# Will this change to a Trainium2 kernel pass its check?

The kernel runs 3 model parts in a row (bertb, ebf, cerebras) on the 8 cores of one Trainium2 chip. It is written with Tile and Bass and kept as a source tree under src/, which a build step joins into one file. The check builds it, runs it in the instruction-level simulator with the race detector on, and compares the outputs with a reference. The source before the change passes.

## The change

~~~diff
--- a/src/bertb/config.py
+++ b/src/bertb/config.py
@@ -4,7 +4,7 @@
 A_TOKENS, B_TOKENS = 512, 768
 A, B = 64, 96
 GROUP = {"A": 4, "B": 6}
-PARTS = (("A", 384, 2), ("B", 0, 3))
+PARTS = (("B", 0, 3), ("A", 384, 2))
 SHARD = ("core_a", "core_b")
 def shard_spec():
     by_head = (None, SHARD)
--- a/src/bertb/ffn.py
+++ b/src/bertb/ffn.py
@@ -5,23 +5,22 @@
 from src.common.types import AF, P
 from src.common.views import tile_of
 M = FF // P
-def up(ctx):
+OWN = {"A": A, "B": B}
+def up(ctx, part):
     nc, mem = ctx.nc, ctx.mem
-    cols, ring = ctx.share["b.cols"], Ring(mem, range(8))
+    cols, ring = ctx.share["b.cols"], Ring(mem, (2, 3, 6, 7))
     for m in range(M):
-        ps = ring.next(P, A + B)
-        accumulate(nc, ps[:], ((tile_of(mem["b.wup"][:, k, :], m, M), mem["b.x1T"][:, k, :]) for k in range(KT)))
-        last = nc.scalar.activation(mem["b.hid"][:, m, :], ps[:], AF.Gelu_apprx_tanh, bias=cols.col("up", m), scale=1.0)
-    return last
+        ps = ring.next(P, OWN[part])
+        accumulate(nc, ps[:], ((tile_of(mem["b.wup"][:, k, :], m, M), mem[f"b.x1T{part}"][:, k, :]) for k in range(KT)))
+        nc.scalar.activation(mem[f"b.hid{part}"][:, m, :], ps[:], AF.Gelu_apprx_tanh, bias=cols.col("up", m), scale=1.0)
 def down(ctx, part):
-    nc, mem = ctx.nc, ctx.mem
-    first, n = (0, B) if part == "B" else (B, A)
+    nc, mem, n = ctx.nc, ctx.mem, OWN[part]
     r, small = mem[f"b.r{part}"], mem[f"b.small{part}"]
-    ps = mem.bank(0 if part == "B" else 2, (n, D))
+    ps = mem.bank(0, (n, D))
     for a, size in chunks(D, 512):
-        terms = [(mem["b.hid"][:, k, first : first + n], mem["b.wdown"][:, k, a : a + size]) for k in range(M)]
+        terms = [(mem[f"b.hid{part}"][:, k, :], mem["b.wdown"][:, k, a : a + size]) for k in range(M)]
         accumulate(nc, ps[:, a : a + size], [*terms, (ctx.consts.ones[0:1, :n], mem["b.rows"][:, 1, a : a + size])])
     evac.add(nc, r[:], ps[:], r[:])
-    norms.stats(ctx, r[:], small)
+    norms.stats(ctx, r[:], small, "pool")
     norms.apply(ctx, r[:], small, (mem[f"b.y{part}"][:],), mem["b.gm"], mem["b.bm"], r[:])
 
--- a/src/bertb/plan.py
+++ b/src/bertb/plan.py
@@ -21,8 +21,6 @@
         Buf("b.wo", (8, D), "b.in", "b.mix"),
         Buf("b.wup", (KT, FF), "b.in", "b.up"),
         Buf("b.wdown", (FF // 128, D), "b.in", "b.down"),
-        Buf("b.hid", (FF // 128, A + B), "b.up", "b.down"),
-        Buf("b.x1T", (KT, A + B), "b.mix", "b.up"),
         *(Buf(f"b.{n}", (D,), "b.in", "b.mix", parts=B) for n in ("ga", "ba")),
         *(Buf(f"b.{n}", (D,), "b.in", "b.down", parts=B) for n in ("gm", "bm")),
     ]
@@ -33,6 +31,8 @@
             Buf(f"b.own{part}", (D,), "b.in", "b.mix", parts=own),
             Buf(f"b.r{part}", (D,), "b.mix", "b.down", F32, parts=own),
             Buf(f"b.h{part}", (D,), "b.mix", "b.up", parts=own),
+            Buf(f"b.x1T{part}", (KT, own), "b.mix", "b.up"),
+            Buf(f"b.hid{part}", (FF // 128, own), "b.up", "b.down"),
             Buf(f"b.y{part}", (D,), "b.down", "e.merge", parts=own),
             Buf(f"b.small{part}", (16,), "b.mix", "b.down", F32, parts=own),
         ]
--- a/src/bertb/proj.py
+++ b/src/bertb/proj.py
@@ -10,7 +10,7 @@
     nc, mem = ctx.nc, ctx.mem
     n = B if part == "B" else A
     got, own, r, h, small = (mem[f"b.{k}{part}"] for k in ("got", "own", "r", "h", "small"))
-    ps = mem.bank(0 if part == "A" else 2, (n, D))
+    ps = mem.bank(0, (n, D))
     for a, size in chunks(D, 512):
         terms = [(ctx.consts.ones[0:1, :n], mem["b.rows"][:, 0, a : a + size])]
         for slot, parts in ((0, P), (1, 64)):
@@ -18,9 +18,8 @@
             terms += [(mine[g], mem["b.wo"][:parts, slot * 4 + g, a : a + size]) for g in range(4)]
         last = accumulate(nc, ps[:, a : a + size], terms)
     evac.add(nc, r[:], ps[:], own[:])
-    norms.stats(ctx, r[:], small)
+    norms.stats(ctx, r[:], small, "act" if part == "B" else "pool")
     norms.apply(ctx, r[:], small, (h[:], r[:]), mem["b.ga"], mem["b.ba"], r[:])
-    first = 0 if part == "B" else B
-    to_features(ctx, Ring(mem, (4 if part == "A" else 5,)), h[:], mem["b.x1T"][:, :, first : first + n], "act")
+    to_features(ctx, Ring(mem, (4 if part == "A" else 5,)), h[:], mem[f"b.x1T{part}"][:], "act")
     return last
 
--- a/src/bertb/qkv.py
+++ b/src/bertb/qkv.py
@@ -34,7 +34,7 @@
                 out = mem["b.kT"][base : base + 64, 2 * slot + base // 64, start : start + n]
                 evac.add_bias(ctx.nc, "act", out, ps[base : base + 64], cols.col(f"k{slot}", 0, 64, base))
     own = HALF * (ctx.pid % 2)
-    for start, n in ((384, 256), (0, 384)):
+    for start, n in ((0, 384), (384, 256)):
         for slot, parts in ((0, P), (1, 64)):
             ps = _project(ctx, acc, "q", slot, parts, xT[:, :, bass.ds(own + start, n)])
             for base in range(0, parts, 64):
--- a/src/common/consts.py
+++ b/src/common/consts.py
@@ -2,7 +2,7 @@
 from src.common.types import ALU, EPS, F32, P
 def buffers(first, last):
     return [Buf("k.ident", (P,), first, last), Buf("k.ones", (P,), first, last),
-            Buf("k.eps", (1,), first, last, F32), Buf("k.zeros", (4,), first, last)]
+            Buf("k.power", (1,), first, last, F32), Buf("k.eps", (1,), first, last, F32), Buf("k.zeros", (4,), first, last)]
 class Consts:
     def __init__(self, ctx):
         nc, mem = ctx.nc, ctx.mem
@@ -10,7 +10,8 @@
         nc.gpsimd.memset(self.ident[:], 0.0)
         nc.gpsimd.affine_select(out=self.ident[:], in_=self.ident[:], compare_op=ALU.not_equal, fill=1.0, base=0, pattern=[[-1, P]], channel_multiplier=1)
         nc.vector.memset(self.ones[:], 1.0)
-        self.eps, self.zeros = mem["k.eps"], mem["k.zeros"]
+        self.eps, self.zeros, self.power = mem["k.eps"], mem["k.zeros"], mem["k.power"]
+        nc.vector.memset(self.power[:], -0.5)
         nc.vector.memset(self.eps[:], EPS)
         nc.vector.memset(self.zeros[:], 0.0)
 
--- a/src/common/norms.py
+++ b/src/common/norms.py
@@ -1,7 +1,7 @@
 from src.common.order import follow
 from src.common.types import AF, ALU
 CHUNK = 384
-def stats(ctx, x, small):
+def stats(ctx, x, small, root="act"):
     nc, n = ctx.nc, x.shape[0]
     width = x.shape[1]
     pieces = -(-width // CHUNK)
@@ -9,9 +9,13 @@
     for c in range(pieces):
         nc.vector.bn_stats(out=raw[:, c, :], in_=x[:, c * CHUNK : min(width, (c + 1) * CHUNK)])
     nc.vector.bn_aggr(out=small[:n, 0:2], in_=raw)
-    inverse_root(ctx, small[:n, 1:2])
-def inverse_root(ctx, var):
+    inverse_root(ctx, small[:n, 1:2], root)
+def inverse_root(ctx, var, root="act"):
     nc, n = ctx.nc, var.shape[0]
+    if root == "pool":
+        nc.gpsimd.tensor_tensor(out=var, in0=var, in1=ctx.consts.eps[:n, :], op=ALU.add)
+        nc.gpsimd.tensor_tensor(out=var, in0=var, in1=ctx.consts.power[:n, :], op=ALU.pow)
+        return
     nc.scalar.activation(var, var, AF.Ln, bias=ctx.consts.eps[:n, :], scale=1.0)
     nc.scalar.activation(var, var, AF.Exp, scale=-0.5)
 def tables(ctx, after=None):
--- a/src/ebf/consts.py
+++ b/src/ebf/consts.py
@@ -6,6 +6,9 @@
     nc.gpsimd.affine_select(out=flip[:], in_=flip[:], compare_op=ALU.not_equal, fill=1.0, base=1 - TILE, pattern=[[1, TILE]], channel_multiplier=1)
     nc.gpsimd.memset(mask[:], 0.0)
     nc.gpsimd.memset(mask[:, HALO : HALO + T], 1.0)
+def edges_of_gathered(ctx):
+    ctx.nc.gpsimd.memset(ctx.mem["e.xh"][:, 0], 0.0)
+    ctx.nc.gpsimd.memset(ctx.mem["e.xh"][:, 9], 0.0)
 def diagonals(ctx):
     nc, cols, diag = ctx.nc, ctx.share["t.cols"], ctx.mem["e.diag"]
     for i in range(cols.n):
--- a/src/ebf/norm.py
+++ b/src/ebf/norm.py
@@ -10,9 +10,7 @@
 def gather(ctx, y):
     nc, mem = ctx.nc, ctx.mem
     small, xn, xnT, xh = mem["e.small"], mem["e.xn"], mem["e.xnT"], mem["e.xh"]
-    nc.gpsimd.memset(xh[:, 0], 0.0)
-    nc.gpsimd.memset(xh[:, 9], 0.0)
-    norms.stats(ctx, y[:], small)
+    norms.stats(ctx, y[:], small, "pool")
     norms.center(ctx, y[:], small, xn[:])
     to_features(ctx, Ring(mem, (4,)), xn[:], xnT[:].rearrange("p k (u m) -> p k u m", m=GROUP), "dve", true_order)
     exchange.all_gather(ctx, xh[:, 1:9], xnT[:], "R p k t -> S p R k t")
--- a/src/ebf/plan.py
+++ b/src/ebf/plan.py
@@ -8,8 +8,8 @@
         Buf("e.raw", (112,), "b.in", "b.mix"),
         Buf("e.cols", (112,), "b.in", "e.down", F32),
         Buf("t.raw", (120,), "b.in", "b.mix"),
-        Buf("t.cols", (120,), "b.in", "b.up", F32),
-        Buf("e.diag", ((TAPS + MERGE_TAPS) * m, 128), "b.up", "e.merge"),
+        Buf("t.cols", (120,), "b.in", "e.in", F32),
+        Buf("e.diag", ((TAPS + MERGE_TAPS) * m, 128), "e.x", "e.merge"),
         Buf("e.flip", (TILE,), "b.in", "e.att"),
         Buf("e.mask", (WIN + 8 * OWN,), "b.in", "e.merge"),
         Buf("e.bias", (HEADS, TILES, T), "b.mix", "e.att", parts=TILE),
@@ -25,7 +25,7 @@
         Buf("e.wmdown", (MUP // 128, D), "e.qkv", "e.down"),
         Buf("e.xn", (D,), "b.down", "e.x", parts=OWN),
         Buf("e.xnT", (KT, OWN), "b.down", "e.in"),
-        Buf("e.xh", (10, KT, OWN), "b.down", "e.in"),
+        Buf("e.xh", (10, KT, OWN), "b.mix", "e.in"),
         Buf("e.edge", (KT, 8), "e.x", "e.x"),
         Buf("e.ha", (KT, T), "e.x", "e.att"),
         Buf("e.hq", (KT, 8 * Q), "e.x", "e.qkv"),
--- a/src/schedule.py
+++ b/src/schedule.py
@@ -33,20 +33,23 @@
     stage(ctx)
     b_att.run(ctx)
     stage(ctx)
-    for part in "AB":
+    for part in "BA":
         b_proj.send(ctx, part)
     for name in ("e.cols", "t.cols", "c.cols"):
         ctx.share[name].convert(ctx)
     e_consts.early(ctx)
-    b_proj.run(ctx, "A")
+    e_consts.edges_of_gathered(ctx)
+    stage(ctx)
     landed = b_proj.run(ctx, "B")
     e_loads.w_in(ctx, 0, landed)
     e_loads.attention(ctx, landed)
-    norms.tables(ctx, b_ffn.up(ctx))
-    e_consts.diagonals(ctx)
+    b_ffn.up(ctx, "B")
+    b_proj.run(ctx, "A")
+    b_ffn.down(ctx, "B")
+    stage(ctx)
+    e_norm.gather(ctx, ctx.mem["b.yB"])
     e_loads.output(ctx, None)
-    b_ffn.down(ctx, "B")
-    e_norm.gather(ctx, ctx.mem["b.yB"])
+    b_ffn.up(ctx, "A")
     b_ffn.down(ctx, "A")
     stage(ctx)
 def ebf(ctx):
@@ -55,6 +58,7 @@
     e_qkv.prepare(ctx)
     e_loads.merge(ctx, landed)
     e_norm.all_tokens(ctx)
+    e_consts.diagonals(ctx)
     e_local.expand(ctx, 1)
     e_local.center(ctx)
     last = e_local.expand(ctx, 0)
~~~

## Review

The diff moves calls in src/schedule.py, adds stage(ctx) calls, moves lifetime bounds in src/ebf/plan.py and splits b.hid and b.x1T by part in src/bertb/plan.py. This look reads the first 80 lines of src/schedule.py, to ask what stands around the changed order of the b part.

~~~text
$ cat -n src/schedule.py | sed -n '1,80p'
1	from contextlib import ExitStack
2	from src.bertb import attention as b_att, ffn as b_ffn, loads as b_loads, output as b_out, plan as b_plan, proj as b_proj, qkv as b_qkv
3	from src.cerebras import attention as c_att, ffn as c_ffn, loads as c_loads, norm as c_norm, pick as c_pick, plan as c_plan, proj as c_proj, qkv as c_qkv
4	from src.common import consts, norms
5	from src.common.arena import Arena
6	from src.common.context import Ctx
7	from src.common.order import stage
8	from src.common.stream import Stream
9	from src.ebf import attention as e_att, consts as e_consts, ffn as e_ffn, loads as e_loads, local as e_local, merge as e_merge, norm as e_norm, plan as e_plan, qkv as e_qkv
10	STAGES = (*b_plan.STAGES, *e_plan.STAGES, *c_plan.STAGES)
11	def buffers():
12	    return [*consts.buffers(STAGES[0], STAGES[-1]), *b_plan.buffers(), *e_plan.buffers(), *c_plan.buffers()]
13	def run(tc, ins, outs):
14	    with ExitStack() as stack:
15	        mem = Arena(tc, stack, buffers(), STAGES)
16	        ctx = Ctx(tc, {k: v[:] for k, v in ins.items()}, [o[:] for o in outs], mem, tc.nc.partition_id())
17	        ctx.stream = Stream(ctx)
18	        ctx.consts = consts.Consts(ctx)
19	        bert(ctx)
20	        ebf(ctx)
21	        cerebras(ctx)
22	def bert(ctx):
23	    b_loads.first(ctx)
24	    b_qkv.prepare(ctx)
25	    b_loads.second(ctx)
26	    e_loads.vectors(ctx)
27	    c_loads.vectors(ctx)
28	    b_loads.third(ctx)
29	    ctx.share["b.cols"].convert(ctx, "act")
30	    norms.tables(ctx)
31	    b_qkv.run(ctx)
32	    e_loads.w_in(ctx, 1)
33	    stage(ctx)
34	    b_att.run(ctx)
35	    stage(ctx)
36	    for part in "AB":
37	        b_proj.send(ctx, part)
38	    for name in ("e.cols", "t.cols", "c.cols"):
39	        ctx.share[name].convert(ctx)
40	    e_consts.early(ctx)
41	    b_proj.run(ctx, "A")
42	    landed = b_proj.run(ctx, "B")
43	    e_loads.w_in(ctx, 0, landed)
44	    e_loads.attention(ctx, landed)
45	    norms.tables(ctx, b_ffn.up(ctx))
46	    e_consts.diagonals(ctx)
47	    e_loads.output(ctx, None)
48	    b_ffn.down(ctx, "B")
49	    e_norm.gather(ctx, ctx.mem["b.yB"])
50	    b_ffn.down(ctx, "A")
51	    stage(ctx)
52	def ebf(ctx):
53	    e_norm.own_window(ctx)
54	    landed = e_norm.edges(ctx)
55	    e_qkv.prepare(ctx)
56	    e_loads.merge(ctx, landed)
57	    e_norm.all_tokens(ctx)
58	    e_local.expand(ctx, 1)
59	    e_local.center(ctx)
60	    last = e_local.expand(ctx, 0)
61	    for part in "BA":
62	        b_out.send(ctx, part, landed)
63	    e_loads.ffn(ctx, last)
64	    norms.tables(ctx, last)
65	    e_local.normalize(ctx)
66	    e_qkv.run(ctx)
67	    for part in "BA":
68	        b_out.store(ctx, part)
69	    stage(ctx)
70	    e_att.run(ctx)
71	    stage(ctx)
72	    e_att.send(ctx)
73	    e_local.convolve(ctx)
74	    e_local.project(ctx)
75	    landed = e_merge.attention_output(ctx)
76	    c_loads.first(ctx, landed)
77	    c_loads.second(ctx, landed)
78	    c_att.mask(ctx)
79	    c_pick.make(ctx)
80	    e_merge.run(ctx, ctx.mem["b.yB"])
~~~

The result shows stage imported from src/common/order.py without its body, and Arena built from buffers() and STAGES at line 15; the order of lifetime names lies in the plan modules. This look follows that call: how does Arena turn the first and last names into bytes?

~~~text
$ cat -n src/common/arena.py | sed -n '1,70p'
1	from dataclasses import dataclass
2	from random import Random
3	from src.common.types import BF16, F32, P, size_of
4	SBUF_BYTES = 212_800
5	BANK_BYTES = 2048
6	TRIES = 400
7	BANKS = 8
8	@dataclass(frozen=True)
9	class Buf:
10	    name: str
11	    free: tuple
12	    first: str
13	    last: str
14	    dtype: object = BF16
15	    parts: int = P
16	    @property
17	    def nbytes(self):
18	        n = size_of(self.dtype)
19	        for f in self.free:
20	            n *= f
21	        return -(-n // 32) * 32
22	def assign(bufs, stages):
23	    at = {s: i for i, s in enumerate(stages)}
24	    spans = {b.name: (at[b.first], at[b.last]) for b in bufs}
25	    assert len(spans) == len(bufs) and all(a <= b for a, b in spans.values())
26	    order, dice, worst = sorted(bufs, key=lambda b: (-b.nbytes, b.name)), Random(1), None
27	    for _ in range(TRIES):
28	        offsets, worst = _place(order, spans)
29	        if worst is None:
30	            return offsets
31	        order.remove(worst)
32	        order.insert(dice.randrange(max(1, len(order) // 2)), worst)
33	    raise AssertionError(f"arena: {worst.name} ({worst.nbytes} B) does not fit in {worst.first}..{worst.last}")
34	def _place(order, spans):
35	    placed, offsets = [], {}
36	    for b in order:
37	        first, last = spans[b.name]
38	        spot = 0
39	        for low, high, a, z in sorted(placed):
40	            if a <= last and first <= z:
41	                if spot + b.nbytes <= low:
42	                    break
43	                spot = max(spot, high)
44	        if spot + b.nbytes > SBUF_BYTES:
45	            return None, b
46	        placed.append((spot, spot + b.nbytes, first, last))
47	        offsets[b.name] = spot
48	    return offsets, None
49	class Arena:
50	    def __init__(self, tc, stack, bufs, stages):
51	        self.offsets = assign(bufs, stages)
52	        self.bufs = {b.name: b for b in bufs}
53	        self.sbuf = stack.enter_context(tc.sbuf_pool(name="arena", bufs=1))
54	        self.psum = stack.enter_context(tc.psum_pool(name="banks", bufs=1))
55	        self.tiles, self.count = {}, 0
56	    def __getitem__(self, name):
57	        if name not in self.tiles:
58	            b = self.bufs[name]
59	            self.tiles[name] = self.sbuf.tile([b.parts, *b.free], b.dtype, name=name.replace(".", "_"), offset=self.offsets[name])
60	        return self.tiles[name]
61	    def fresh(self, name):
62	        self.tiles.pop(name, None)
63	        return self[name]
64	    def bank(self, first, shape, dtype=F32):
65	        self.count += 1
66	        return self.psum.tile(list(shape), dtype, name=f"bank{first}_{self.count}", offset=first * BANK_BYTES)
67	class Ring:
68	    def __init__(self, arena, slots):
69	        self.arena, self.slots, self.turn = arena, list(slots), 0
70	    def next(self, *shape, dtype=F32):
~~~

Arena places tiles first fit by size, and two tiles may share bytes when their stage spans do not overlap (lines 36 to 48). The diff runs b_ffn.up for B before b_proj.run for A, and a tile first in b.up could lie on one last in b.mix. This look follows the hunk in src/bertb/plan.py: what are the stages and spans there?

~~~text
$ cat -n src/bertb/plan.py | sed -n '1,60p'
1	from src.bertb.config import A, A_TOKENS, B, B_TOKENS, D, FF, GROUP, HEADS, KT, T
2	from src.common.arena import Buf
3	from src.common.types import F32
4	STAGES = ("b.in", "b.qkv", "b.att", "b.mix", "b.up", "b.down")
5	def buffers():
6	    out = [
7	        *(Buf(f"b.x{part}{half}", (m // 2, D), "b.in", "b.qkv") for half in range(2) for part, m in GROUP.items()),
8	        Buf("b.xT", (KT, T), "b.in", "b.att"),
9	        *(Buf(f"b.w{n}", (KT, HEADS * 64), "b.in", "b.att") for n in "qkv"),
10	        Buf("b.bv", (HEADS * 64,), "b.in", "b.att"),
11	        Buf("b.raw", (32,), "b.in", "b.qkv"),
12	        Buf("b.cols", (32,), "b.in", "b.up", F32),
13	        Buf("b.rows", (2, D), "b.in", "b.down", parts=1),
14	        Buf("b.kT", (HEADS, T), "b.qkv", "b.att"),
15	        Buf("b.qT", (HEADS, T // 2), "b.qkv", "b.att"),
16	        Buf("b.v", (T // 128, HEADS, 128), "b.qkv", "b.att"),
17	        *(Buf(f"b.pT{i}", (T // 128, 384), "b.att", "b.att") for i in range(2)),
18	        Buf("b.part", (2, 3, 3), "b.att", "b.att", F32),
19	        Buf("b.top", (2, 3), "b.att", "b.att"),
20	        *(Buf(f"b.{n}", (384,), "b.att", "b.att", F32, parts=64) for n in ("log", "inv")),
21	        Buf("b.wo", (8, D), "b.in", "b.mix"),
22	        Buf("b.wup", (KT, FF), "b.in", "b.up"),
23	        Buf("b.wdown", (FF // 128, D), "b.in", "b.down"),
24	        Buf("b.hid", (FF // 128, A + B), "b.up", "b.down"),
25	        Buf("b.x1T", (KT, A + B), "b.mix", "b.up"),
26	        *(Buf(f"b.{n}", (D,), "b.in", "b.mix", parts=B) for n in ("ga", "ba")),
27	        *(Buf(f"b.{n}", (D,), "b.in", "b.down", parts=B) for n in ("gm", "bm")),
28	    ]
29	    for part, tokens, own in (("A", A_TOKENS, A), ("B", B_TOKENS, B)):
30	        out += [
31	            Buf(f"b.mix{part}", (8, 2, own // 2), "b.att", "b.mix"),
32	            Buf(f"b.got{part}", (2, 8, own // 2), "b.att", "b.mix"),
33	            Buf(f"b.own{part}", (D,), "b.in", "b.mix", parts=own),
34	            Buf(f"b.r{part}", (D,), "b.mix", "b.down", F32, parts=own),
35	            Buf(f"b.h{part}", (D,), "b.mix", "b.up", parts=own),
36	            Buf(f"b.y{part}", (D,), "b.down", "e.merge", parts=own),
37	            Buf(f"b.small{part}", (16,), "b.mix", "b.down", F32, parts=own),
38	        ]
39	    return out
~~~

The result answers: six stages, b.wo, b.ga, b.ba, b.ownA and b.gotA end in b.mix, b.wup, b.cols, b.hA and the new b.x1TA end in b.up, while b.hidB starts in b.up and b.yB in b.down; by the diff, proj for A reads b.wo, b.ga, b.ba, b.ownA and b.gotA after up for B, and up for A reads b.wup, b.cols and b.x1TA after down for B. Which spans and sizes do the e tiles have?

~~~text
$ cat -n src/ebf/plan.py | sed -n '1,70p'
1	from src.common.arena import Buf
2	from src.common.types import F32
3	from src.ebf.config import D, GATE, HEADS, KT, MERGE_TAPS, MUP, OWN, PAIR, Q, T, TAPS, TILE, TILES, WIN
4	STAGES = ("e.x", "e.in", "e.qkv", "e.att", "e.conv", "e.mix", "e.merge", "e.up", "e.down")
5	def buffers():
6	    m = GATE // 128
7	    out = [
8	        Buf("e.raw", (112,), "b.in", "b.mix"),
9	        Buf("e.cols", (112,), "b.in", "e.down", F32),
10	        Buf("t.raw", (120,), "b.in", "b.mix"),
11	        Buf("t.cols", (120,), "b.in", "b.up", F32),
12	        Buf("e.diag", ((TAPS + MERGE_TAPS) * m, 128), "b.up", "e.merge"),
13	        Buf("e.flip", (TILE,), "b.in", "e.att"),
14	        Buf("e.mask", (WIN + 8 * OWN,), "b.in", "e.merge"),
15	        Buf("e.bias", (HEADS, TILES, T), "b.mix", "e.att", parts=TILE),
16	        *(Buf(f"e.w{n}", (KT, HEADS * 64), "b.mix", "e.att") for n in "qkv"),
17	        Buf("e.rows", (2, D), "b.in", "e.down", parts=1),
18	        Buf("e.bv", (HEADS * 64,), "b.in", "e.att"),
19	        Buf("e.win1", (KT, GATE), "b.att", "e.in"),
20	        Buf("e.win0", (KT, GATE), "b.mix", "e.in"),
21	        Buf("e.wo", (8, D), "e.x", "e.mix"),
22	        Buf("e.wout", (m, D), "b.down", "e.conv"),
23	        Buf("e.wmerge", (m, D), "e.x", "e.merge"),
24	        Buf("e.wmup", (KT, MUP), "e.qkv", "e.up"),
25	        Buf("e.wmdown", (MUP // 128, D), "e.qkv", "e.down"),
26	        Buf("e.xn", (D,), "b.down", "e.x", parts=OWN),
27	        Buf("e.xnT", (KT, OWN), "b.down", "e.in"),
28	        Buf("e.xh", (10, KT, OWN), "b.down", "e.in"),
29	        Buf("e.edge", (KT, 8), "e.x", "e.x"),
30	        Buf("e.ha", (KT, T), "e.x", "e.att"),
31	        Buf("e.hq", (KT, 8 * Q), "e.x", "e.qkv"),
32	        Buf("e.hg", (KT, WIN), "e.x", "e.in"),
33	        Buf("e.both", (2 * m, WIN), "e.in", "e.conv"),
34	        Buf("e.kT", (2, T), "e.qkv", "e.att"),
35	        Buf("e.qT", (HEADS, 8 * Q), "e.qkv", "e.att"),
36	        Buf("e.v", (T // 128, HEADS, 128), "e.qkv", "e.att"),
37	        *(Buf(f"e.p{i}", (T,), "e.att", "e.att", parts=TILE) for i in range(4)),
38	        *(Buf(f"e.pT{i}", (T // 128, 8 * Q), "e.att", "e.att") for i in range(2)),
39	        Buf("e.peak", (4,), "e.att", "e.att", F32),
40	        *(Buf(f"e.{n}", (8 * Q,), "e.att", "e.att", F32, parts=64) for n in ("log", "inv")),
41	        Buf("e.mix", (8, 2, Q), "e.att", "e.merge"),
42	        Buf("e.got", (8, 2, Q), "e.att", "e.mix"),
43	        Buf("e.cen", (m, WIN), "e.in", "e.conv"),
44	        Buf("e.sq", (m, WIN), "e.in", "e.qkv"),
45	        Buf("e.rstd", (WIN,), "e.qkv", "e.qkv"),
46	        Buf("e.var", (WIN,), "e.qkv", "e.qkv", F32),
47	        Buf("e.z", (m, PAIR), "e.conv", "e.conv"),
48	        Buf("e.pair", (2 * KT, PAIR), "e.conv", "e.merge"),
49	        Buf("e.sum", (2 * KT, OWN), "e.merge", "e.merge"),
50	        Buf("e.hid", (MUP // 128, OWN), "e.up", "e.down"),
51	        Buf("e.hT", (KT, OWN), "e.merge", "e.up"),
52	        Buf("e.h", (D,), "e.merge", "e.up", parts=OWN),
53	        Buf("e.r", (D,), "e.merge", "e.down", F32, parts=OWN),
54	        Buf("e.t", (D,), "e.merge", "e.merge", F32, parts=OWN),
55	        Buf("e.y", (2, D), "e.down", "c.up", parts=OWN),
56	        Buf("e.small", (16,), "b.down", "e.down", F32, parts=OWN),
57	    ]
58	    return out + [Buf(f"e.{n}", (D,), "e.x", "e.merge", parts=OWN) for n in ("gm", "bm")]
~~~

The result gives the e spans: e.wout, e.xn, e.xnT and e.small start in b.down, and the diff makes e_norm.gather and e_loads.output run before b_ffn.up for A. The byte offsets decide each overlap, and they need the constants. What values do D, FF, KT, T, HEADS, GATE, OWN and the others have across src/?

~~~text
$ grep -rnE '^[A-Z][A-Za-z0-9_, ]* = [-0-9A-Z(]' src
src/ebf/config.py:1:T, D, FF, GATE, MUP = 768, 768, 3072, 1536, 1536
src/ebf/config.py:2:HEADS, HD = 3, 64
src/ebf/config.py:3:KT = D // 128
src/ebf/config.py:4:OWN = 96
src/ebf/config.py:5:GROUP = 6
src/ebf/config.py:6:HALO = 4
src/ebf/config.py:7:WIN = OWN + 2 * HALO
src/ebf/config.py:8:PAIR = OWN + 2
src/ebf/config.py:9:Q = 49
src/ebf/config.py:10:TILE = 2 * Q
src/ebf/config.py:11:TILES = 4
src/ebf/config.py:12:XH = 828
src/ebf/config.py:13:TAPS, MERGE_TAPS = 7, 3
src/ebf/config.py:14:SHARD = ("core_a", "core_b")
src/ebf/merge.py:9:M = GATE // P
src/ebf/plan.py:4:STAGES = ("e.x", "e.in", "e.qkv", "e.att", "e.conv", "e.mix", "e.merge", "e.up", "e.down")
src/ebf/ffn.py:7:M = MUP // P
src/ebf/loads.py:6:PADDED = 1540
src/ebf/local.py:8:M = GATE // P
src/schedule.py:10:STAGES = (*b_plan.STAGES, *e_plan.STAGES, *c_plan.STAGES)
src/common/arena.py:4:SBUF_BYTES = 212_800
src/common/arena.py:5:BANK_BYTES = 2048
src/common/arena.py:6:TRIES = 400
src/common/arena.py:7:BANKS = 8
src/common/stream.py:2:RING = 12
src/common/evac.py:2:ADD = ALU.add
src/common/attention.py:5:ENGINES = ("dve", "act")
src/common/types.py:7:P = 128
src/common/types.py:8:CORES = 8
src/common/types.py:10:EPS = 1e-05
src/common/norms.py:3:CHUNK = 384
src/cerebras/config.py:1:T, D, FF, HALF = 256, 1536, 6144, 768
src/cerebras/config.py:2:HD = 128
src/cerebras/config.py:3:KH = HALF // 128
src/cerebras/config.py:4:KT = D // 128
src/cerebras/config.py:5:TILES = T // 128
src/cerebras/config.py:6:COLS = D // 8
src/cerebras/config.py:7:HID = FF // 8
src/cerebras/config.py:8:HM = HID // 128
src/cerebras/config.py:9:SLOTS, OWN, GROUP = 3, 96, 6
(61 lines in all)
~~~

The result gives the e constants (T 768, GATE 1536, MUP 1536, HEADS 3, OWN 96) but the list stopped before src/bertb/config.py, which the diff touches and which the sizes in src/bertb/plan.py need. What values does it define for A, B, D, FF, KT, T and HEADS?

~~~text
$ grep -rnE = src/bertb/config.py
1:T, D, FF = 1280, 768, 3072
2:HEADS, HD = 3, 64
3:KT = D // 128
4:A_TOKENS, B_TOKENS = 512, 768
5:A, B = 64, 96
6:GROUP = {"A": 4, "B": 6}
7:PARTS = (("A", 384, 2), ("B", 0, 3))
8:SHARD = ("core_a", "core_b")
10:    by_head = (None, SHARD)
11:    spec = {f"bertb_w_{n}": by_head for n in "qkv"}
12:    spec |= {f"bertb_b_{n}": (SHARD,) for n in "qkv"}
~~~

The spans of the c tiles are also part of buffers() at line 12 of src/schedule.py, and their sizes enter the first fit of src/common/arena.py. Do any c tiles start early enough to share stages with the b tiles?

~~~text
$ grep -rnE 'Buf\(|STAGES' src/cerebras/plan.py
4:STAGES = ("c.x", "c.qkv", "c.att", "c.proj", "c.norm", "c.up", "c.down", "c.out")
7:        *(Buf(f"c.w{n}", (KT, 256), "e.conv", "c.qkv") for n in "qkv"),
8:        Buf("c.wup", (KT, HM * 128), "e.conv", "c.up"),
9:        Buf("c.wo", (KT, COLS), "e.mix", "c.proj"),
10:        Buf("c.wdown", (HM, D), "e.mix", "c.down"),
11:        Buf("c.raw", (64,), "b.in", "b.mix"),
12:        Buf("c.cols", (64,), "b.in", "c.up", F32),
13:        Buf("c.bv", (256,), "e.mix", "c.qkv"),
14:        Buf("c.rows", (2, COLS), "b.in", "c.out", parts=1),
15:        Buf("c.mask", (384,), "e.mix", "c.att"),
16:        Buf("c.xn", (768,), "e.down", "c.x", parts=OWN),
17:        Buf("c.xnT", (KH, OWN), "e.down", "c.qkv"),
18:        Buf("c.xh", (8, KH, OWN), "e.down", "c.x"),
19:        Buf("c.hT", (KT, SLOTS * OWN), "c.x", "c.qkv"),
20:        Buf("c.kT", (2, T), "c.qkv", "c.att"),
21:        Buf("c.qT", (2, T), "c.qkv", "c.att"),
22:        Buf("c.v", (TILES, 2, 128), "c.qkv", "c.att"),
23:        *(Buf(f"c.p{i}", (T,), "c.att", "c.att") for i in range(3)),
24:        *(Buf(f"c.pT{i}", (TILES, 128), "c.att", "c.att") for i in range(3)),
25:        *(Buf(f"c.peak{i}", (3,), "c.att", "c.att", F32) for i in range(3)),
26:        Buf("c.mix", (3, 128), "c.att", "c.norm"),
27:        Buf("c.got", (8, 3, 128), "c.att", "c.proj"),
28:        Buf("c.x3", (8, COLS), "e.down", "c.proj", parts=OWN),
29:        Buf("c.pick", (2 * 128 + OWN,), "e.merge", "c.proj", parts=OWN),
30:        Buf("c.res", (TILES, COLS), "c.proj", "c.out", F32),
31:        Buf("c.pack", (TILES, PACK), "c.proj", "c.up", F32),
32:        Buf("c.all", (8, TILES, PACK), "c.proj", "c.norm", F32),
33:        Buf("c.small", (TILES, 2), "c.norm", "c.norm", F32),
34:        Buf("c.x2", (TILES, D), "c.norm", "c.norm"),
35:        Buf("c.h2T", (KT, T), "c.norm", "c.up"),
36:        Buf("c.hid", (HM, T), "c.up", "c.down"),
37:        Buf("c.part", (TILES, D), "c.down", "c.out"),
38:        *(Buf(f"c.sums{t}", (8, COLS), "c.down", "c.out") for t in range(TILES)),
39:        *(Buf(f"c.y{t}", (COLS,), "c.out", "c.out") for t in range(TILES)),
40:        *(Buf(f"c.ys{t}", (D,), "c.down", "c.out") for t in range(TILES)),
~~~

The two results give bertb D 768, FF 3072, KT 6, HEADS 3, and c tiles that mostly start at e.conv or later. Worked in size order: b.wdown 0 to 36864, b.wup to 73728, e.bias, e.win0 and e.win1 to 129024, then b.wo at 129024. Which library lines handle a pool tile that overlaps an older one?

~~~text
$ grep -rnE 'def (tile|release|_release|.*overlap|.*alloc.*)\(|overlap|after release|released' lib/concourse/tile.py
(library or docs, not printed)
~~~

The result points into lib/concourse/tile.py, to a tile method at line 1581 and an overlaps flag at 596 and 2147, but those lines do not show how a pool tile at a given offset treats an older tile. Do the docs pages state what happens when a tile is used after another has been placed on its bytes?

~~~text
$ grep -rnE '(offset=|overlap).*(tile|pool)|(tile|pool).*(offset=|overlap)|released tile|after (its|it is|the) release|freed tile|stale|deadlock' docs
(library or docs, not printed)
~~~

The result points to docs/trainium-docs/programming-models/02-tile.md line 48 on tile offsets: tiles placed by offset are allowed to overlap, and the first write of a tile waits for the last use of the tiles written before it on its bytes. This look opens those lines: does an older tile that is read after a newer overlapping tile was written stop the build, wait for ever, or read foreign bytes?

~~~text
$ cat -n docs/trainium-docs/programming-models/02-tile.md | sed -n '46,72p'
(library or docs, not printed)
~~~

The result answers in part: a tile placed with offset= gets its first write only after every tile that was written there before it has been used for the last time. So the order of the instructions matters. What order do stage and follow in src/common/order.py, named in the diff through stage(ctx), impose on the instructions?

~~~text
$ cat -n src/common/order.py | sed -n '1,60p'
1	from concourse import mybir
2	def depend(ctx, later, earlier, sync):
3	    kind = mybir.DependencyClass.Sync if sync else mybir.DependencyClass.NoSync
4	    ctx.tc.add_manual_dep(later, earlier.name, mybir.DependencyInfo(kind, mybir.DependencyReason.DATA), reason="order of the queues and links")
5	def follow(ctx, later, earlier, sync=True):
6	    depend(ctx, later.ins, earlier.ins, sync)
7	def stage(ctx):
8	    ctx.tc.no_sync_barrier()
~~~

The result shows stage is tc.no_sync_barrier and follow a manual dependency; what the barrier forbids is not shown. By the diff b.yB is written before the new barrier and b.wup is read by part A after it. Where are PARTS and PACK used in src/, and does any other line use ALU.pow or a no_sync_barrier?

~~~text
$ grep -rnE '\bPACK\b|\bPARTS\b|ALU\.pow|no_sync_barrier|SLOTS, OWN' src
src/common/order.py:8:    ctx.tc.no_sync_barrier()
src/cerebras/config.py:9:SLOTS, OWN, GROUP = 3, 96, 6
src/cerebras/config.py:12:PACK = COLS // 2 + 6
src/cerebras/plan.py:1:from src.cerebras.config import COLS, D, HM, KH, KT, OWN, PACK, SLOTS, T, TILES
src/cerebras/plan.py:31:        Buf("c.pack", (TILES, PACK), "c.proj", "c.up", F32),
src/cerebras/plan.py:32:        Buf("c.all", (8, TILES, PACK), "c.proj", "c.norm", F32),
src/bertb/config.py:7:PARTS = (("A", 384, 2), ("B", 0, 3))
src/bertb/attention.py:2:from src.bertb.config import HEADS, PARTS, T
src/bertb/attention.py:9:    for part, start, tiles in PARTS:
~~~

The result shows PARTS used at line 9 of src/bertb/attention.py, PACK equal to COLS // 2 + 6, no ALU.pow in the unchanged source, and order.py:8 as the one no_sync_barrier. Placement by hand now puts b.yB on bytes of b.wup, while part A reads b.wup after the new barrier. Does the check stop on that wait?

## Verdict

1. The change runs up B, proj A and down B, puts a barrier (stage, order.py:7-8), then gather, up A and down A. STAGES (bertb/plan.py:4) still puts b.up wholly before b.down.
2. Before, up ran once for both parts, so b.wup [b.in, b.up] was finished before down wrote b.yB [b.down, e.merge]. Sharing bytes was safe.
3. Now b.yB is written before the barrier and b.wup is read by up A after it. The first write of a tile placed with offset= waits for the last use of each tile written there before it (02-tile.md:48). A barrier that keeps the later work behind makes this a cycle.
4. Do they share bytes? First fit (arena.py:34-48) gives b.wdown 0-36864, b.wup 36864-73728, c.wdown 30720-49152 and c.wup 49152-67584. The plain size order likely overflows 212800, and failed tiles are reinserted (arena.py:27-32). Worked by hand, b.yB likely fails and moves ahead of c.wk, landing at 67584-69120 inside b.wup. The random draws were recalled, not printed.
5. b.hidB at b.wo's bytes, and e.xn, e.xnT on b.wup, also wait for later reads, but each pair lies within one stage with no data cycle found; the scheduler may likely reorder them.
6. Open: Pool's support for pow, the exact barrier rule, PARTS order inside attention, and exchange order. The b.yB wait weighs most: deadlock.

Forecast: deadlock.

## The check

~~~text
tile_stack_bertb_ebf_cerebras.py: 45 modules, 1698 lines
E   concourse.bass_interp.DeadlockException: Deadlock detected!
E   Tile b_yB_1469 (needed by I-1471, InstTensorScalarPtr from src/common/norms.py:29) is waiting for a slot of tag 'offset=67584 bytes=1536 bufs=1 align_bytes=32' of pool 'arena' (bufs=1); live tiles on the bytes of that tag's free slots: b_wup_186.
E   If tiles on the same bytes must be live at the same time, give one of them other bytes, for example with offset= or a larger ring window.
Core 0 deadlocked waiting for tile slot b_yB_1469 (space=SB, bytes=196608, tag=Some("offset=67584 bytes=1536 bufs=1 align_bytes=32_arena_95")) in I-1471
(cores stuck: [0]; every core's waits and its program are in check.log)
1 failed
~~~

## Finding the cause

The check did stop on that wait: b_yB, first written at I-1471 from src/common/norms.py:29, needs bytes 67584 onward, where b_wup is still live. This look asks check.log whether the barrier stands between the write and the instructions that still hold b_wup.

~~~text
$ grep -rnE 'wup|I-1471\b|b_yB|[Bb]arrier' check.log
3:Core 0, ins I-1472, InstTileBarrier from src/common/order.py:8 deadlocked waiting for instruction I-1471, InstTensorScalarPtr from src/common/norms.py:29 to start in instruction I-1472
4:Core 0, ins I-1476, InstBNStats from src/common/norms.py:10 deadlocked waiting for instruction I-1471, InstTensorScalarPtr from src/common/norms.py:29 to complete in instruction I-1476
5:Core 0, ins I-1476, InstBNStats from src/common/norms.py:10 deadlocked waiting for instruction I-1472, InstTileBarrier from src/common/order.py:8 to start in instruction I-1476
6:Core 0, ins I-1477, InstBNStats from src/common/norms.py:10 deadlocked waiting for instruction I-1471, InstTensorScalarPtr from src/common/norms.py:29 to complete in instruction I-1477
7:Core 0, ins I-1477, InstBNStats from src/common/norms.py:10 deadlocked waiting for instruction I-1472, InstTileBarrier from src/common/order.py:8 to start in instruction I-1477
10:Core 0, ins I-1478, InstBNStatsAggregate from src/common/norms.py:11 deadlocked waiting for instruction I-1472, InstTileBarrier from src/common/order.py:8 to start in instruction I-1478
12:Core 0, ins I-1479, InstTensorTensor from src/common/norms.py:16 deadlocked waiting for instruction I-1472, InstTileBarrier from src/common/order.py:8 to start in instruction I-1479
15:Core 0, ins I-1480, InstTensorTensor from src/common/norms.py:17 deadlocked waiting for instruction I-1472, InstTileBarrier from src/common/order.py:8 to start in instruction I-1480
17:Core 0, ins I-1481, InstTensorScalarPtr from src/common/norms.py:32 deadlocked waiting for instruction I-1471, InstTensorScalarPtr from src/common/norms.py:29 to complete in instruction I-1481
19:Core 0, ins I-1481, InstTensorScalarPtr from src/common/norms.py:32 deadlocked waiting for instruction I-1472, InstTileBarrier from src/common/order.py:8 to start in instruction I-1481
21:Core 0, ins I-1483, InstMatmult from src/common/transpose.py:9 deadlocked waiting for instruction I-1472, InstTileBarrier from src/common/order.py:8 to start in instruction I-1483
24:Core 0, ins I-1484, InstMatmult from src/common/transpose.py:9 deadlocked waiting for instruction I-1472, InstTileBarrier from src/common/order.py:8 to start in instruction I-1484
27:Core 0, ins I-1485, InstMatmult from src/common/transpose.py:9 deadlocked waiting for instruction I-1472, InstTileBarrier from src/common/order.py:8 to start in instruction I-1485
32:Core 0, ins I-1486, InstMatmult from src/common/transpose.py:9 deadlocked waiting for instruction I-1472, InstTileBarrier from src/common/order.py:8 to start in instruction I-1486
37:Core 0, ins I-1487, InstMatmult from src/common/transpose.py:9 deadlocked waiting for instruction I-1472, InstTileBarrier from src/common/order.py:8 to start in instruction I-1487
44:Core 0, ins I-1488, InstMatmult from src/common/transpose.py:9 deadlocked waiting for instruction I-1472, InstTileBarrier from src/common/order.py:8 to start in instruction I-1488
[cut]
~~~

The write that stopped is in norms.apply for part B, before the new barrier, and src/bertb/ffn.py in the diff reads b.wup again for part A after it. This look asks which lines of the changed src/ read b.wup, b.cols, b.x1T and write b.y, so that each lifetime can be set.

~~~text
$ grep -rnE 'b\.wup|b\.cols|b\.x1T|b\.hid|b\.y|b\.small' src
src/schedule.py:29:    ctx.share["b.cols"].convert(ctx, "act")
src/schedule.py:50:    e_norm.gather(ctx, ctx.mem["b.yB"])
src/schedule.py:84:    e_merge.run(ctx, ctx.mem["b.yB"])
src/bertb/proj.py:23:    to_features(ctx, Ring(mem, (4 if part == "A" else 5,)), h[:], mem[f"b.x1T{part}"][:], "act")
src/bertb/output.py:6:    src = ctx.mem[f"b.y{part}"]
src/bertb/plan.py:12:        Buf("b.cols", (32,), "b.in", "b.up", F32),
src/bertb/plan.py:22:        Buf("b.wup", (KT, FF), "b.in", "b.up"),
src/bertb/plan.py:34:            Buf(f"b.x1T{part}", (KT, own), "b.mix", "b.up"),
src/bertb/plan.py:35:            Buf(f"b.hid{part}", (FF // 128, own), "b.up", "b.down"),
src/bertb/plan.py:36:            Buf(f"b.y{part}", (D,), "b.down", "e.merge", parts=own),
src/bertb/plan.py:37:            Buf(f"b.small{part}", (16,), "b.mix", "b.down", F32, parts=own),
src/bertb/ffn.py:11:    cols, ring = ctx.share["b.cols"], Ring(mem, (2, 3, 6, 7))
src/bertb/ffn.py:14:        accumulate(nc, ps[:], ((tile_of(mem["b.wup"][:, k, :], m, M), mem[f"b.x1T{part}"][:, k, :]) for k in range(KT)))
src/bertb/ffn.py:15:        nc.scalar.activation(mem[f"b.hid{part}"][:, m, :], ps[:], AF.Gelu_apprx_tanh, bias=cols.col("up", m), scale=1.0)
src/bertb/ffn.py:18:    r, small = mem[f"b.r{part}"], mem[f"b.small{part}"]
src/bertb/ffn.py:21:        terms = [(mem[f"b.hid{part}"][:, k, :], mem["b.wdown"][:, k, a : a + size]) for k in range(M)]
src/bertb/ffn.py:25:    norms.apply(ctx, r[:], small, (mem[f"b.y{part}"][:],), mem["b.gm"], mem["b.bm"], r[:])
src/bertb/loads.py:20:    cols = ctx.share["b.cols"] = Columns(ctx, "b", {
src/bertb/loads.py:31:    weight(ctx, "b.wup", "bertb_w_up", 3)
src/bertb/qkv.py:21:    mem, cols = ctx.mem, ctx.share["b.cols"]
~~~

The new barrier comes from stage, and src/common/order.py:8 calls tc.no_sync_barrier there, whose rule was left open before. This look asks what lib/concourse/tile.py says of the order of instructions before and after it.

~~~text
$ grep -rnE no_sync_barrier lib/concourse/tile.py
(nothing)
~~~

check.log answers it: the barrier I-1472 waits for I-1471 to start, and instructions behind it, such as the matmuls I-1483 to I-1488, wait for the barrier; lib/concourse/tile.py names no no_sync_barrier. src/bertb/ffn.py lines 11 to 15 read b.cols, b.wup and b.x1T. Does the arena still find a place when these three live through b.down?

The message names b_yB, first written by I-1471 (src/common/norms.py:29), waiting for bytes 67584 to 69120 that b_wup still holds. src/bertb/plan.py:22 ends b.wup in b.up and line 36 starts b.yB in b.down, so src/common/arena.py may give them the same bytes. The change to src/schedule.py runs b_ffn.down for B before a new stage(ctx) and b_ffn.up for A after it, and up reads b.wup at src/bertb/ffn.py:14. I-1471 waits for those reads; what is called after the barrier waits for I-1472 to start, and the barrier waits for I-1471 to start. That is the cycle. b.x1TA and b.cols are read by the same late up and also end in b.up.

~~~diff
--- a/src/bertb/plan.py
+++ b/src/bertb/plan.py
@@ -9,7 +9,7 @@
         *(Buf(f"b.w{n}", (KT, HEADS * 64), "b.in", "b.att") for n in "qkv"),
         Buf("b.bv", (HEADS * 64,), "b.in", "b.att"),
         Buf("b.raw", (32,), "b.in", "b.qkv"),
-        Buf("b.cols", (32,), "b.in", "b.up", F32),
+        Buf("b.cols", (32,), "b.in", "b.down", F32),
         Buf("b.rows", (2, D), "b.in", "b.down", parts=1),
         Buf("b.kT", (HEADS, T), "b.qkv", "b.att"),
         Buf("b.qT", (HEADS, T // 2), "b.qkv", "b.att"),
@@ -19,7 +19,7 @@
         Buf("b.top", (2, 3), "b.att", "b.att"),
         *(Buf(f"b.{n}", (384,), "b.att", "b.att", F32, parts=64) for n in ("log", "inv")),
         Buf("b.wo", (8, D), "b.in", "b.mix"),
-        Buf("b.wup", (KT, FF), "b.in", "b.up"),
+        Buf("b.wup", (KT, FF), "b.in", "b.down"),
         Buf("b.wdown", (FF // 128, D), "b.in", "b.down"),
         *(Buf(f"b.{n}", (D,), "b.in", "b.mix", parts=B) for n in ("ga", "ba")),
         *(Buf(f"b.{n}", (D,), "b.in", "b.down", parts=B) for n in ("gm", "bm")),
@@ -31,7 +31,7 @@
             Buf(f"b.own{part}", (D,), "b.in", "b.mix", parts=own),
             Buf(f"b.r{part}", (D,), "b.mix", "b.down", F32, parts=own),
             Buf(f"b.h{part}", (D,), "b.mix", "b.up", parts=own),
-            Buf(f"b.x1T{part}", (KT, own), "b.mix", "b.up"),
+            Buf(f"b.x1T{part}", (KT, own), "b.mix", "b.down"),
             Buf(f"b.hid{part}", (FF // 128, own), "b.up", "b.down"),
             Buf(f"b.y{part}", (D,), "b.down", "e.merge", parts=own),
             Buf(f"b.small{part}", (16,), "b.mix", "b.down", F32, parts=own),
~~~

The cycle between b.yB and b.wup should go, because the two spans now overlap in b.down and the arena must keep them apart. The check likely passes; the risk is that the arena finds no place within its 400 tries, since SBUF is nearly full in those stages.

~~~text
tile_stack_bertb_ebf_cerebras.py: 45 modules, 1698 lines
Relative error of output 0 in the simulator: 2.595e-03
Relative error of output 1 in the simulator: 4.678e-03
Relative error of output 2 in the simulator: 5.329e-03
1 passed
~~~

The fix was run again with one part left out at a time (lines of the changed kernel):
- src/bertb/plan.py:12: not needed, the check passes without it.
- src/bertb/plan.py:22: needed; without it: E   concourse.bass_interp.DeadlockException: Deadlock detected!
- src/bertb/plan.py:34: not needed, the check passes without it.

What is left of the fix, which passes:

~~~diff
--- a/src/bertb/plan.py
+++ b/src/bertb/plan.py
@@ -19,7 +19,7 @@
         Buf("b.top", (2, 3), "b.att", "b.att"),
         *(Buf(f"b.{n}", (384,), "b.att", "b.att", F32, parts=64) for n in ("log", "inv")),
         Buf("b.wo", (8, D), "b.in", "b.mix"),
-        Buf("b.wup", (KT, FF), "b.in", "b.up"),
+        Buf("b.wup", (KT, FF), "b.in", "b.down"),
         Buf("b.wdown", (FF // 128, D), "b.in", "b.down"),
         *(Buf(f"b.{n}", (D,), "b.in", "b.mix", parts=B) for n in ("ga", "ba")),
         *(Buf(f"b.{n}", (D,), "b.in", "b.down", parts=B) for n in ("gm", "bm")),
~~~

## Why

src/bertb/plan.py ended b.wup in b.up and started b.yB in b.down, so src/common/arena.py could give both the same bytes. The changed src/schedule.py calls down for B, which first writes b.yB, before a stage(ctx), and up for A, which reads b.wup, after it. The message shows b_yB, needed by I-1471, waiting at offset 67584 while b_wup was live; in check.log the barrier I-1472 waits for I-1471 to start, and instructions behind it wait for the barrier. Keeping b.wup through b.down passed, and leaving that line out brought back a deadlock; no run took the barrier away.

In these runs, a first write called before a barrier, with reads of an earlier-written tile on the same bytes called behind it, deadlocked the build; calling b.wup's reads before b.yB's write, or keeping their bytes apart, held.

Read before the verdict: src/schedule.py:1-80, src/common/arena.py:1-70, src/bertb/plan.py:1-60, src/ebf/plan.py:1-70, docs/trainium-docs/programming-models/02-tile.md:46-72, src/common/order.py:1-60.
